# Will this change to a Trainium2 kernel pass its check?

The kernel runs 4 model parts in a row (aimv2, gmlpb, mamba370, rnnt) on the 8 cores of one Trainium2 chip. It is written with Tile and Bass and kept as a source tree under src/, which a build step joins into one file. The check builds it, runs it in the instruction-level simulator with the race detector on, and compares the outputs with a reference. The source before the change passes.

## The change

~~~diff
--- a/src/aimv2/front.py
+++ b/src/aimv2/front.py
@@ -126,5 +126,5 @@
             flips = [lambda sec, n=n, step=step: step(sec, self.s[n][:, 0:FREE], self.cs[n]) for n, step in enumerate(own)]
             self.rounds(SPLIT, ROWS + 2, Filler(flips))
 SPLIT = 8
-LAG = 3
+LAG = 2
 
--- a/src/common/stream.py
+++ b/src/common/stream.py
@@ -11,15 +11,22 @@
         self.count, self.gate = 0, None
     def hold(self, gate):
         self.gate = gate
-    def load(self, tile, *pairs):
+    def load(self, tile, *pairs, flight=None):
         env, sync, sem = self.env, self.env.nc.sync, self.sems[self.count % RING]
         with env.tc.tile_critical(name=f"load{self.count}", done={(sem, 16 * len(pairs)): [tile]}):
             if self.gate is not None:
                 sync.wait_ge(self.gate.sem, 1)
-            for out, in_ in pairs:
+            for n, (out, in_) in enumerate(pairs):
+                if flight and n >= flight:
+                    sync.wait_ge(sem, 16 * (n + 1 - flight))
                 sync.dma_start(out=out, in_=in_).then_inc(sem, 16)
         self.count, self.gate = self.count + 1, None
         return tile
+FLIGHT = 3
+def pieces(out, src, n):
+    k = out.shape[1]
+    edges = [k * i // n for i in range(n + 1)]
+    return [(out[:, lo:hi], src[:, lo:hi]) for lo, hi in zip(edges, edges[1:])]
 def tiles(ap, p=128):
     return ap.rearrange("(k p) m -> p k m", p=p)
 
--- a/src/gmlpb/weights.py
+++ b/src/gmlpb/weights.py
@@ -1,7 +1,7 @@
 from src.common import tokens
 from src.common.env import ALU, AXIS_X, BF16, F32
 from src.common.pe import flips, product
-from src.common.stream import tiles
+from src.common.stream import FLIGHT, pieces, tiles
 from src.common.vectors import Columns, rows_of
 from src.gmlpb.config import DIM, FT, HALF, K, OWN, TOKENS, U, WIDE
 TILES = TOKENS // 128
@@ -17,7 +17,7 @@
     src = tiles(env.ins["gmlpb_w_in0"][:])
     if name == "out":
         w = env.keep("g.wout", [OWN, U, DIM], BF16)
-        env.stream.load(w, (w[:], tiles(env.ins["gmlpb_w_out0"][:], OWN)))
+        env.stream.load(w, *pieces(w[:], tiles(env.ins["gmlpb_w_out0"][:], OWN), 4), flight=FLIGHT)
     else:
         lo = {"side": HALF, "main": 0}[name]
         w = env.keep("g.w" + name, [128, K, HALF], BF16)
--- a/src/mamba370/weights.py
+++ b/src/mamba370/weights.py
@@ -1,7 +1,7 @@
 from concourse import bass
 from src.common.env import ACT, ALU, BF16, F32
 from src.common.pe import matmul
-from src.common.stream import tiles
+from src.common.stream import FLIGHT, pieces, tiles
 from src.common.vectors import Columns, rows_of
 from src.mamba370.config import DIM, KJ, KO, OWN_HEADS, T, TAPS, UT, VAL, VT
 FOLDED = (("m.wu", "m.wue", UT * 128), ("m.wz", "m.wze", VAL), ("m.wdt", "m.wdte", OWN_HEADS))
@@ -38,7 +38,8 @@
 def load_out(env, half):
     n = KO // 2
     w = env.tile(f"m.wo{half}", [128, n, DIM], BF16)
-    env.stream.load(w, (w[:], tiles(env.ins["mamba370_w_o"][128 * n * half : 128 * n * (half + 1)])))
+    src = tiles(env.ins["mamba370_w_o"][128 * n * half : 128 * n * (half + 1)])
+    env.stream.load(w, *pieces(w[:], src, 8 if half else 1), flight=FLIGHT)
     env.kept.setdefault("m.wo", []).append(w)
 def diagonals(env):
     vec, table, ident = env["m.vec"], env["m.cols"], env["c.ident"]
--- a/src/rnnt/weights.py
+++ b/src/rnnt/weights.py
@@ -1,6 +1,6 @@
 from src.common.env import BF16
 from src.common.pe import flips
-from src.common.stream import tiles
+from src.common.stream import FLIGHT, pieces, tiles
 from src.common.vectors import Columns, rows_of
 from src.rnnt.config import DIM, GATES, K, SEQS, U, UP
 BIAS = {"b_in": (0, GATES), "b_mup": (GATES, UP), "b_mdown": (GATES + UP, DIM), "b_o": (GATES + UP + DIM, DIM)}
@@ -23,5 +23,5 @@
     shapes = {"w_in": ("r.win", K, GATES), "w_back": ("r.wback", K, GATES), "w_o": ("r.wo", K, DIM), "w_mup": ("r.wup", K, UP), "w_mdown": ("r.wdown", U, DIM)}
     key, k, m = shapes[name]
     t = env.keep(key, [128, k, m], BF16)
-    env.stream.load(t, (t[:], tiles(env.ins["rnnt_" + name][:])))
+    env.stream.load(t, *pieces(t[:], tiles(env.ins["rnnt_" + name][:]), 8 if k > K else 4), flight=2 if name in ("w_mup", "w_mdown") else FLIGHT)
 
--- a/src/schedule.py
+++ b/src/schedule.py
@@ -34,9 +34,9 @@
     norms.constants(env)
     consts.upper(env, 512)
     embed.columns(env)
-    loads.rows(env, 0, 4)
+    loads.rows(env, 0, 3)
     loads.qkv(env)
-    loads.rows(env, 4, 10)
+    loads.rows(env, 3, 10)
     loads.wo(env)
     loads.gate_up(env, 0, 0)
     loads.gate_up(env, 0, 1)
~~~

## Review

The change splits stream loads into several DMAs on one semaphore, lowers LAG and moves one row load. What does src/common/stream.py hold before the change, in particular RING, the semaphores and how the count of a reused semaphore is handled?

~~~text
$ cat -n src/common/stream.py | sed -n '1,60p'
1	RING = 12
2	class Gate:
3	    def __init__(self, env, name):
4	        self.sem = env.tc.alloc_semaphore(f"gate_{name}")
5	    def open(self, sec, engine):
6	        sec.engine(engine).nop().then_inc(self.sem, 1)
7	class Stream:
8	    def __init__(self, env):
9	        self.env = env
10	        self.sems = [env.tc.alloc_semaphore(f"load{n}") for n in range(RING)]
11	        self.count, self.gate = 0, None
12	    def hold(self, gate):
13	        self.gate = gate
14	    def load(self, tile, *pairs):
15	        env, sync, sem = self.env, self.env.nc.sync, self.sems[self.count % RING]
16	        with env.tc.tile_critical(name=f"load{self.count}", done={(sem, 16 * len(pairs)): [tile]}):
17	            if self.gate is not None:
18	                sync.wait_ge(self.gate.sem, 1)
19	            for out, in_ in pairs:
20	                sync.dma_start(out=out, in_=in_).then_inc(sem, 16)
21	        self.count, self.gate = self.count + 1, None
22	        return tile
23	def tiles(ap, p=128):
24	    return ap.rearrange("(k p) m -> p k m", p=p)
~~~

Lines 1 to 24 show a ring of 12 semaphores, one per load by count modulo RING, and a done entry at 16 per pair; they do not show how a reused semaphore is reset. Which pages and lines of docs describe semaphore races and tile_critical with done?

~~~text
$ grep -rnE 'tile_critical|[Ss]emaphore race|race detector|in order|out of order' docs
(library or docs, not printed)
~~~

The docs search pointed to the Tile page's section on critical sections from line 118. How does the Tile page define the done mapping, its thresholds, reuse of a semaphore and waits inside the body?

~~~text
$ cat -n docs/trainium-docs/programming-models/02-tile.md | sed -n '112,172p'
(library or docs, not printed)
~~~

The docs search says nothing yet about a wait for a part of several DMA increments. Which docs lines deal with a wait_ge that several DMAs on one semaphore can satisfy?

~~~text
$ grep -rnE 'SemaphoreRace|same semaphore|partial (count|wait)|one semaphore|intermediate (value|count)' docs
(library or docs, not printed)
~~~

The Tile page says that Tile keeps the tally of a semaphore listed in done from one section to the next and raises a body's constant waits on it by the tally at entry, so ring reuse is handled. The last docs search pointed to 05-dma-engines.md line 152, on an intermediate count with two DMAs in flight. What exactly does that page forbid or allow?

~~~text
$ cat -n docs/trainium-docs/engines/05-dma-engines.md | sed -n '138,160p'
(library or docs, not printed)
~~~

The diff sets LAG from 3 to 2 at the end of src/aimv2/front.py. Where is LAG used there, and which tiles, banks or counters depend on it?

~~~text
$ cat -n src/aimv2/front.py | sed -n '58,130p'
58	            self.copy(e, [cps], [self.ck[g]], self.k[:, at : at + n], ps)
59	        elif e == "act":
60	            self.sec.do(e, [cps], [self.cq[g]], "mul", out=self.q[:, at : at + n], in_=ps, mul=SCALE)
61	        else:
62	            self.sec.do(e, [cps], [self.cq[g]], "tensor_scalar", out=self.q[:, at : at + n], in0=ps, scalar1=SCALE, scalar2=None, op0=ALU.mult)
63	    def group(self, which, g, ps, cps, e):
64	        for i in range(4 * g, 4 * g + WIDTHS[g] // 128):
65	            self.project(which, i, ps, cps)
66	        self.evacuate(which, g, ps, cps, e)
67	    def thirds(self):
68	        third = lambda n, g: self.s[n][:, FREE * g : FREE * (g + 1)]
69	        keys = [(third(0, 0), self.cs[0]), (third(0, 1), self.cs[0]), (third(0, 2), self.cs2[0])]
70	        return keys, (third(1, 0), self.cs[1]), [(third(1, 1), self.cs[1]), (third(1, 2), self.cs2[1]), (third(1, 0), self.cs[1])]
71	    def emit_embed(self):
72	        with Section(self.env, "embed") as self.sec:
73	            self.cells(self.sec)
74	            keys, queries, values = self.thirds()
75	            self.warm()
76	            for i in range(3):
77	                self.square(i)
78	            self.scale(0)
79	            for i in range(ROWS):
80	                if i + 1 < ROWS:
81	                    self.scale(i + 1)
82	                self.flip(i)
83	                if i + 3 < ROWS:
84	                    self.square(i + 3)
85	                self.keep(i)
86	                if i == LAG - 1:
87	                    self.fold()
88	                if i >= LAG:
89	                    self.embed(i - LAG, keys, queries, values)
90	            for i in range(ROWS - LAG, ROWS - 2):
91	                self.embed(i, keys, queries, values)
92	            for i in (ROWS - 2, ROWS - 1):
93	                self.project(1, i, *keys[2])
94	            for g, e in enumerate(("act", "dve", "act")):
95	                self.evacuate(1, g, *keys[g], e)
96	    def embed(self, i, keys, queries, values):
97	        self.project(1, i, *keys[i // 4])
98	        if i < 4:
99	            self.project(0, i, *queries)
100	        self.project(2, i, *values[i // 4])
101	        if i == 3:
102	            self.evacuate(0, 0, *queries, "act")
103	            self.evacuate(2, 0, *values[0], "dve")
104	    def emit(self, filler):
105	        with Section(self.env, "front") as self.sec:
106	            self.cells(self.sec)
107	            _, _, values = self.thirds()
108	            self.scores(0)
109	            self.evacuate(2, 1, *values[1], "act")
110	            for i in (ROWS - 2, ROWS - 1):
111	                self.project(2, i, *values[2])
112	            self.evacuate(2, 2, *values[2], "act")
113	            self.top(0)
114	            self.scores(1)
115	            self.exp(0)
116	            self.group(0, 1, self.t[1], self.ct[1], "act")
117	            self.top(1)
118	            self.exp(1)
119	            self.divide(0)
120	            self.scores(2)
121	            self.group(0, 2, self.t[0], self.ct[0], "dve")
122	            self.rounds(0, SPLIT, filler)
123	    def emit_rest(self, own):
124	        with Section(self.env, "front2") as self.sec:
125	            Attend.cells(self, self.sec)
126	            flips = [lambda sec, n=n, step=step: step(sec, self.s[n][:, 0:FREE], self.cs[n]) for n, step in enumerate(own)]
127	            self.rounds(SPLIT, ROWS + 2, Filler(flips))
128	SPLIT = 8
129	LAG = 3
~~~

Lines 79 to 95 of front.py show that LAG decides at which i fold runs and which row embed takes; 05-dma-engines.md line 152 says that, when two DMAs in flight share a semaphore, a later DMA's engines can help to meet the count awaited for the earlier one. What do fold, flip, keep, square and project read and write in the earlier lines?

~~~text
$ cat -n src/aimv2/front.py | sed -n '1,58p'
1	from src.aimv2.attend import Attend
2	from src.aimv2.config import DIM, FREE, K, ROWS, SCALE, TOKENS, WIDTHS
3	from src.common.env import ACT, ALU, BF16, F32
4	from src.common.filler import Filler
5	from src.common.norms import rstd_column
6	from src.common.pe import flips, matmul, product
7	from src.common.section import Section
8	WARM = 40
9	class Front(Attend):
10	    def __init__(self, env):
11	        super().__init__(env)
12	        self.h = env.keep("a.h", [128, K, TOKENS], BF16)
13	        self.w, self.x = env["a.wqkv"], env["a.x"]
14	        self.xn = [env.tile("a.xn", [128, DIM], BF16) for _ in range(3)]
15	        self.junk = env.tile("a.junk", [128, DIM], BF16)
16	        self.ss = env.tile("a.ss1", [128, ROWS], F32)
17	        self.rstd = env.tile("a.rstd1", [128, ROWS], F32)
18	    def cells(self, sec):
19	        super().cells(sec)
20	        c = sec.part
21	        self.cx = [c(x) for x in self.x]
22	        self.cxn = [c(t) for t in self.xn]
23	        self.cjunk = c(self.junk)
24	        self.css, self.crstd = [c(self.ss) for _ in range(ROWS)], [c(self.rstd) for _ in range(ROWS)]
25	        self.ch = [c(self.h) for _ in range(ROWS)]
26	        self.cws = sec.parts(self.w, K)
27	    def warm(self):
28	        ones, ps = self.env["c.ones"], self.t[1][:, 0:128]
29	        self.sec.pe([self.sec.cell(ones)], [self.ct[1]], [matmul(ps, ones[:], ones[:], True, True) for _ in range(WARM)])
30	    def square(self, i):
31	        ss, rstd = self.ss[:, i : i + 1], self.rstd[:, i : i + 1]
32	        self.sec.do("act", [self.cx[i]], [self.cjunk, self.css[i]], "activation", out=self.junk[:], in_=self.x[i][:], func=ACT.Square, scale=1.0 / 32, accum_out=ss)
33	        rstd_column(self.env, self.sec, rstd, ss, self.css[i], self.crstd[i])
34	    def scale(self, i):
35	        self.sec.do("dve", [self.cx[i], self.crstd[i]], [self.cxn[i % 3]], "tensor_scalar",
36	                    out=self.xn[i % 3][:], in0=self.x[i][:], scalar1=self.rstd[:, i : i + 1], scalar2=None, op0=ALU.mult)
37	    def flip(self, i):
38	        xn, tr = self.xn[i % 3], self.t[i % 2][:].bitcast(BF16).rearrange("p (k t) -> p k t", k=K)
39	        self.sec.pe([self.cxn[i % 3], self.cid], [self.ct[i % 2]], flips([tr[:, k, :] for k in range(K)], [xn[:, k::K] for k in range(K)], self.env["c.ident"][:]))
40	    def keep(self, i):
41	        tr = self.t[i % 2][:].bitcast(BF16).rearrange("p (k t) -> p k t", k=K)
42	        self.sec.do("dve", [self.ct[i % 2]], [self.ch[i]], "tensor_copy", out=self.h[:, :, 128 * i : 128 * (i + 1)], in_=tr)
43	    def fold(self):
44	        g = self.env["a.ga"]
45	        for k in range(K):
46	            self.sec.do("dve", [self.sec.cell(g)], [self.cws[k]], "tensor_scalar", out=self.w[:, :, k, :], in0=self.w[:, :, k, :], scalar1=g[:, k : k + 1], scalar2=None, op0=ALU.mult)
47	    def project(self, which, i, ps, cps):
48	        b = i % 4
49	        out, h, w = ps[:, 128 * b : 128 * (b + 1)], self.h[:, :, 128 * i : 128 * (i + 1)], self.w[:, which]
50	        pairs = [(h[:, k, :], w[:, k, :]) if which == 2 else (w[:, k, :], h[:, k, :]) for k in range(K)]
51	        self.sec.pe([*self.cws, self.ch[i]], [cps], product(out, pairs))
52	    def evacuate(self, which, g, ps, cps, e):
53	        at, n = FREE * g, WIDTHS[g]
54	        ps = ps[:, 0:n]
55	        if which == 2:
56	            self.copy(e, [cps], [self.cv[g]], self.v[:, 4 * g : 4 * g + n // 128, :], ps.rearrange("p (b e) -> p b e", e=128))
57	        elif which == 1:
58	            self.copy(e, [cps], [self.ck[g]], self.k[:, at : at + n], ps)
~~~

front.py imports Section at line 7 and opens the embed section with it at line 72. How does Section in src/common/section.py order engines with its cells, and what do its waits count?

~~~text
$ cat -n src/common/section.py | sed -n '1,80p'
1	LANES = 2
2	ENGINES = {"pe": "tensor", "act": "scalar", "dve": "vector", "pool": "gpsimd", "sp": "sync"}
3	class Cell:
4	    def __init__(self, tile, bank=False):
5	        self.tile, self.bank = tile, bank
6	        self.wrote = None
7	        self.readers = {}
8	class Section:
9	    def __init__(self, env, name):
10	        self.env, self.name = env, name
11	        env.sections += 1
12	        self.lane = env.sections % LANES
13	        self.eng, self.sem, self.count = {}, {}, {}
14	        self.seen = {}
15	        self.cells, self.whole = [], {}
16	        self.done = {}
17	    def engine(self, e):
18	        if e not in self.eng:
19	            self.eng[e] = getattr(self.env.nc, ENGINES[e])
20	            key = (e, self.lane)
21	            if key not in self.env.lanes:
22	                self.env.lanes[key] = self.env.tc.alloc_semaphore(f"steps_{e}{self.lane}")
23	            self.sem[e], self.count[e] = self.env.lanes[key], 0
24	        return self.eng[e]
25	    def __enter__(self):
26	        self.guard = self.env.tc.tile_critical(name=self.name, done=self.done)
27	        self.guard.__enter__()
28	        return self
29	    def __exit__(self, *error):
30	        if error[0] is None:
31	            last = {}
32	            for c in self.cells:
33	                for e, n in (*c.readers.items(), *([c.wrote] if c.wrote else [])):
34	                    key = (id(c.tile), e)
35	                    last[key] = (max(n, last.get(key, (0, None))[0]), c.tile)
36	            for e in self.eng:
37	                self.done.setdefault((self.sem[e], self.count[e]), [])
38	            for (_, e), (n, tile) in last.items():
39	                self.done.setdefault((self.sem[e], n), []).append(tile)
40	        return self.guard.__exit__(*error)
41	    def part(self, tile):
42	        self.cells.append(Cell(tile))
43	        return self.cells[-1]
44	    def parts(self, tile, n):
45	        return [self.part(tile) for _ in range(n)]
46	    def cell(self, tile):
47	        return self._one(tile, False)
48	    def bank(self, tile):
49	        return self._one(tile, True)
50	    def bank_part(self, tile):
51	        self.cells.append(Cell(tile, bank=True))
52	        return self.cells[-1]
53	    def _one(self, tile, bank):
54	        if id(tile) not in self.whole:
55	            self.cells.append(Cell(tile, bank))
56	            self.whole[id(tile)] = self.cells[-1]
57	        return self.whole[id(tile)]
58	    def _wait(self, e, other, count):
59	        if self.seen.get((e, other), 0) < count:
60	            self.eng[e].wait_ge(self.sem[other], count)
61	            self.seen[e, other] = count
62	    def _waits(self, e, reads, writes):
63	        need = {}
64	        for c in (*reads, *writes):
65	            if c.wrote and (c.wrote[0] != e or e != "pe"):
66	                need[c.wrote[0]] = max(need.get(c.wrote[0], 0), c.wrote[1])
67	        for c in (*writes, *(c for c in reads if c.bank)):
68	            for other, n in c.readers.items():
69	                if other != e:
70	                    need[other] = max(need.get(other, 0), n)
71	        for other, n in need.items():
72	            self._wait(e, other, n)
73	    def _note(self, e, reads, writes):
74	        self.count[e] += 1
75	        for c in reads:
76	            c.readers[e] = self.count[e]
77	        for c in writes:
78	            c.wrote, c.readers = (e, self.count[e]), {}
79	    def do(self, e, reads, writes, call, *more, **args):
80	        engine = self.engine(e)
~~~

Section waits in section.py use engine steps, and LAG enters the loop bounds of front.py. The race detector's rule for semaphore waits is not stated in the lines seen so far. Which waits in the library's kernels wait for a multiple of 16?

~~~text
$ grep -rnE 'wait_ge\([^)]*16 ?\*|wait_ge\([^)]*\* ?16|wait_ge\([^)]*DMA_INC' lib/concourse
(library or docs, not printed)
~~~

The search for multiples of 16 pointed to ring_reducescatter.py line 378, a sync wait for b times 16. Does that kernel let two increments of out_sem be outstanding at such a wait?

~~~text
$ cat -n lib/concourse/kernels/custom_comms/ring_reducescatter.py | sed -n '340,415p'
(library or docs, not printed)
~~~

ring_reducescatter.py lines 375 to 378 wait on out_sem[c] for the previous block's write before the next one starts, so that counts do not interleave. Do docs on Bass semaphores state which increments may meet a wait?

~~~text
$ grep -rnE 'increments?.{0,80}(unordered|not ordered|nothing orders|ordered|any order)|(unordered|not ordered|ambiguous).{0,80}(increment|semaphore|wait)|wait.{0,60}(lower|smaller|less) (value|count)' docs
(library or docs, not printed)
~~~

The last search pointed to 05-dma-engines.md line 131, on HWDGE ordering. Does a single issuer's ring order also order the semaphore increments of its DMAs?

~~~text
$ cat -n docs/trainium-docs/engines/05-dma-engines.md | sed -n '129,133p'
(library or docs, not printed)
~~~

Line 131 of 05-dma-engines.md puts an increment behind the earlier writes of its own SDMA engine; that alone does not order whole DMAs across engines. No line read states the detector's rule for a local partial wait. Does the check stop at the partial waits on the load semaphores?

## Verdict

1. The change splits loads of g.wout, m.wo1 and the rnnt weights into 4 or 8 DMAs on one semaphore, with sync waits between, sets LAG to 2 and moves a row load.
2. Before, stream.py lines 16 to 20 listed only the load's full count and made no wait inside the body on that semaphore.
3. LAG: front.py lines 79 to 93 still embed rows 0 to ROWS - 3 in order; fold at i 1 precedes embed(0) at i 2, and cws and ch waits cover both (lines 46 and 51). LAG is closed.
4. Consumers wait for the full count, and by the Tile page Tile adds the entry count to a body's constant waits on a listed semaphore, so ring reuse is closed.
5. Sync queue: new waits need only DMAs already issued ahead of them; gates come first. A deadlock is unlikely.
6. Weighing most: at n 3 with flight 3 the wait is 16 while three DMAs, 48 increments, are out; flight 2 gives 16 of 32. 05-dma-engines.md line 152 says that with two DMAs in flight on one semaphore the later one's early completions can fill the count, so increments of different DMAs can meet it. ring_reducescatter.py lines 375 to 378 avoid this. No data depends on it, and the detector's rule was not found: open, weighed as a likely semaphore race.

Forecast: semaphore race.

## The check

~~~text
tile_stack_aimv2_gmlpb_mamba370_rnnt.py: 41 modules, 1906 lines
E   concourse.bass_interp.WorkerRaceCondition: Worker process crashed during simulation: 1 (exit code 1), 2 (exit code 1), 3 (exit code 1), 4 (exit code 1), 5 (exit code 1), 6 (exit code 1), 7 (exit code 1), 8 (exit code 1)
E   Worker 1 raised bass_rust.SemaphoreRace: SP (I-3155) waits for semaphore $112 load11 >= 48, which can be met by SP (I-3151) (incremented it to 48) and also by SP (I-3153) (incremented it to 80): on hardware the wait may pass after either.
E   (The other workers' errors are in this exception's `raised`, and on stderr.)
1 failed
~~~

## Finding the cause

The run stopped with SemaphoreRace on load11 for a wait of 48 that increments to 48 and to 80 can meet, so the partial wait is what the detector refuses. Which loads are in mamba370/weights.py?

~~~text
$ cat -n src/mamba370/weights.py | sed -n '22,46p'
22	    ident = env.keep("m.id32", [OWN_HEADS, OWN_HEADS], F32)
23	    nc.gpsimd.memset(ident[:], 0.0)
24	    nc.gpsimd.affine_select(out=ident[:], in_=ident[:], pattern=[[-1, OWN_HEADS]], compare_op=ALU.not_equal, fill=1.0, base=0, channel_multiplier=1)
25	    half = env.keep("m.half", [2, 128], BF16)
26	    nc.gpsimd.memset(half[:], 1.0)
27	    nc.gpsimd.affine_select(out=half[:], in_=half[:], pattern=[[1, 128]], compare_op=ALU.is_ge, fill=0.0, base=0, channel_multiplier=-64)
28	    nc.gpsimd.affine_select(out=half[:], in_=half[:], pattern=[[-1, 128]], compare_op=ALU.is_ge, fill=0.0, base=63, channel_multiplier=64)
29	def load(env):
30	    ins, pid, cols = env.ins, env.pid, UT * 128
31	    wu = env.keep("m.wu", [128, 2 * KJ, cols], BF16)
32	    own = tiles(ins["mamba370_w_u"][:, bass.ds(pid * VAL, VAL)])
33	    env.stream.load(wu, (wu[:, :, 0:VAL], own), (wu[:, :, VAL:], tiles(ins["mamba370_w_u"][:, 2048:2304])))
34	    for key, name, n in (("m.wz", "w_z", VAL), ("m.wdt", "w_dt", OWN_HEADS)):
35	        w = env.keep(key, [128, 2 * KJ, n], BF16)
36	        env.stream.load(w, (w[:], tiles(ins["mamba370_" + name][:])))
37	    env.keep("m.conv", [128, UT, TAPS, 128], BF16)
38	def load_out(env, half):
39	    n = KO // 2
40	    w = env.tile(f"m.wo{half}", [128, n, DIM], BF16)
41	    src = tiles(env.ins["mamba370_w_o"][128 * n * half : 128 * n * (half + 1)])
42	    env.stream.load(w, *pieces(w[:], src, 8 if half else 1), flight=FLIGHT)
43	    env.kept.setdefault("m.wo", []).append(w)
44	def diagonals(env):
45	    vec, table, ident = env["m.vec"], env["m.cols"], env["c.ident"]
46	    half, out = env.keep("m.halfg", [128, 2 * KJ], F32), env["m.conv"]
~~~

The message names a wait on load11 that two DMAs of SP can meet; the ring of stream.py supplies that semaphore. Which other lines of src use the stream's sems, count, RING or FLIGHT, so that a load may take several ring semaphores?

~~~text
$ grep -rnE '\.sems\b|stream\.count|RING\b|FLIGHT|flight|pieces\(|stream\.load' src
src/aimv2/weights.py:12:        env.stream.load(xs[i], (xs[i][:], env.ins["aimv2_x"][128 * i : 128 * (i + 1), :]))
src/aimv2/weights.py:15:    env.stream.load(w, *((w[:, n], env.ins["aimv2_w_" + name][:].rearrange("(p k) m -> p k m", k=K)) for n, name in ((1, "k"), (0, "q"), (2, "v"))))
src/aimv2/weights.py:18:    env.stream.load(w, (w[:], tiles(env.ins["aimv2_w_o"][:])))
src/aimv2/weights.py:22:    env.stream.load(t, (t[:], tiles(env.ins["aimv2_w_" + name][:, lo:hi])))
src/aimv2/weights.py:27:    env.stream.load(w, (w[:], tiles(env.ins["aimv2_w_down"][:])[:, lo:hi]))
src/common/stream.py:1:RING = 12
src/common/stream.py:10:        self.sems = [env.tc.alloc_semaphore(f"load{n}") for n in range(RING)]
src/common/stream.py:14:    def load(self, tile, *pairs, flight=None):
src/common/stream.py:15:        env, sync, sem = self.env, self.env.nc.sync, self.sems[self.count % RING]
src/common/stream.py:20:                if flight and n >= flight:
src/common/stream.py:21:                    sync.wait_ge(sem, 16 * (n + 1 - flight))
src/common/stream.py:25:FLIGHT = 3
src/common/stream.py:26:def pieces(out, src, n):
src/common/exchange.py:14:        (recv,) = self.cc.sems
src/common/exchange.py:29:        cc, (recv,) = self.cc, self.cc.sems
src/common/exchange.py:30:        total = sum(1 for rank in range(1, CORES) for _ in pieces(rank))
src/common/exchange.py:40:                for dest, src in pieces(rank):
src/common/store.py:10:        def pieces(rank):
src/common/store.py:17:            for dest, src in pieces(0):
src/gmlpb/weights.py:4:from src.common.stream import FLIGHT, pieces, tiles
src/gmlpb/weights.py:20:        env.stream.load(w, *pieces(w[:], tiles(env.ins["gmlpb_w_out0"][:], OWN), 4), flight=FLIGHT)
src/gmlpb/weights.py:24:        env.stream.load(w, (w[:], src[:, :, lo : lo + HALF]))
src/gmlpb/weights.py:28:    env.stream.load(raw, (raw[:], tiles(w[:])))
src/mamba370/weights.py:4:from src.common.stream import FLIGHT, pieces, tiles
src/mamba370/weights.py:33:    env.stream.load(wu, (wu[:, :, 0:VAL], own), (wu[:, :, VAL:], tiles(ins["mamba370_w_u"][:, 2048:2304])))
src/mamba370/weights.py:36:        env.stream.load(w, (w[:], tiles(ins["mamba370_" + name][:])))
src/mamba370/weights.py:42:    env.stream.load(w, *pieces(w[:], src, 8 if half else 1), flight=FLIGHT)
src/rnnt/weights.py:3:from src.common.stream import FLIGHT, pieces, tiles
src/rnnt/weights.py:26:    env.stream.load(t, *pieces(t[:], tiles(env.ins["rnnt_" + name][:]), 8 if k > K else 4), flight=2 if name in ("w_mup", "w_mdown") else FLIGHT)
~~~

The run's message does not show how Tile treats a tile listed under several done keys with body waits on each. Does the signature or text in tile_rust.pyi limit the number of listed semaphores or their use in body waits?

~~~text
$ cat -n lib/concourse/tile_rust.pyi | sed -n '845,900p'
(library or docs, not printed)
~~~

The change is now in src/common/stream.py. How do its lines stand now, with the flight wait and the pieces helper?

~~~text
$ cat -n src/common/stream.py | sed -n '1,32p'
1	RING = 12
2	class Gate:
3	    def __init__(self, env, name):
4	        self.sem = env.tc.alloc_semaphore(f"gate_{name}")
5	    def open(self, sec, engine):
6	        sec.engine(engine).nop().then_inc(self.sem, 1)
7	class Stream:
8	    def __init__(self, env):
9	        self.env = env
10	        self.sems = [env.tc.alloc_semaphore(f"load{n}") for n in range(RING)]
11	        self.count, self.gate = 0, None
12	    def hold(self, gate):
13	        self.gate = gate
14	    def load(self, tile, *pairs, flight=None):
15	        env, sync, sem = self.env, self.env.nc.sync, self.sems[self.count % RING]
16	        with env.tc.tile_critical(name=f"load{self.count}", done={(sem, 16 * len(pairs)): [tile]}):
17	            if self.gate is not None:
18	                sync.wait_ge(self.gate.sem, 1)
19	            for n, (out, in_) in enumerate(pairs):
20	                if flight and n >= flight:
21	                    sync.wait_ge(sem, 16 * (n + 1 - flight))
22	                sync.dma_start(out=out, in_=in_).then_inc(sem, 16)
23	        self.count, self.gate = self.count + 1, None
24	        return tile
25	FLIGHT = 3
26	def pieces(out, src, n):
27	    k = out.shape[1]
28	    edges = [k * i // n for i in range(n + 1)]
29	    return [(out[:, lo:hi], src[:, lo:hi]) for lo, hi in zip(edges, edges[1:])]
30	def tiles(ap, p=128):
31	    return ap.rearrange("(k p) m -> p k m", p=p)
~~~

The message gives an entry count of 32 on load11 if the first partial wait asks for 16 more, which fits two earlier single-DMA loads. How many loads do rows, gate_up and down in aimv2/weights.py issue for each call?

~~~text
$ cat -n src/aimv2/weights.py | sed -n '7,30p'
7	EDGES = [round(HID * n / DOWN) for n in range(DOWN + 1)]
8	def rows(env, first, last):
9	    xs = env.kept.setdefault("a.x", [])
10	    for i in range(first, last):
11	        xs.append(env.tile("a.x", [128, DIM], BF16))
12	        env.stream.load(xs[i], (xs[i][:], env.ins["aimv2_x"][128 * i : 128 * (i + 1), :]))
13	def qkv(env):
14	    w = env.keep("a.wqkv", [128, 3, K, 128], BF16)
15	    env.stream.load(w, *((w[:, n], env.ins["aimv2_w_" + name][:].rearrange("(p k) m -> p k m", k=K)) for n, name in ((1, "k"), (0, "q"), (2, "v"))))
16	def wo(env):
17	    w = env.keep("a.wo", [128, K, DIM], BF16)
18	    env.stream.load(w, (w[:], tiles(env.ins["aimv2_w_o"][:])))
19	def gate_up(env, c, which):
20	    name, lo, hi = ("gate", "up")[which], WIDE * c, min(WIDE * (c + 1), HID * 128)
21	    t = env.tile(f"a.w{name}{c}", [128, K, hi - lo], BF16)
22	    env.stream.load(t, (t[:], tiles(env.ins["aimv2_w_" + name][:, lo:hi])))
23	    env.kept.setdefault("a.chunks", {})[c, which] = t
24	def down(env, n):
25	    lo, hi = EDGES[n], EDGES[n + 1]
26	    w = env.tile(f"a.wdown{n}", [128, hi - lo, DIM], BF16)
27	    env.stream.load(w, (w[:], tiles(env.ins["aimv2_w_down"][:])[:, lo:hi]))
28	    env.kept.setdefault("a.wdown", []).append((w, lo, hi))
~~~

The lines show loads of a single DMA for rows (one load per row), wo, gate_up and down, and one load of three DMAs for qkv; stream.py lines 14 to 24 hold the sole use of the stream's ring in src. Does giving each outstanding piece its own ring semaphore clear the SemaphoreRace on load11?

SemaphoreRace: SP waits for load11 >= 48, yet I-3151, which brings it to 48, and I-3153, which brings it to 80, can both meet it. In src/common/stream.py, lines 19 to 22 start three DMAs on one semaphore and then, at n = 3, wait for 16 * (3 + 1 - 3) = 16 above the entry count. The message's 48 minus 16 gives an entry count of 32. All three increments are outstanding, so the wait does not say that the first DMA has landed. The added flight wait at lines 20 and 21 set this off; before, the body had no wait on its load semaphore. The load is likely g.wout. Each other load with more pieces than its flight has the same wait, so the cure belongs in load.

~~~diff
--- a/src/common/stream.py
+++ b/src/common/stream.py
@@ -12,15 +12,18 @@
     def hold(self, gate):
         self.gate = gate
     def load(self, tile, *pairs, flight=None):
-        env, sync, sem = self.env, self.env.nc.sync, self.sems[self.count % RING]
-        with env.tc.tile_critical(name=f"load{self.count}", done={(sem, 16 * len(pairs)): [tile]}):
+        env, sync, width = self.env, self.env.nc.sync, min(flight or 1, len(pairs))
+        sems = [self.sems[(self.count + n) % RING] for n in range(width)]
+        done = {(sem, 16 * len(pairs[n::width])): [tile] for n, sem in enumerate(sems)}
+        with env.tc.tile_critical(name=f"load{self.count}", done=done):
             if self.gate is not None:
                 sync.wait_ge(self.gate.sem, 1)
             for n, (out, in_) in enumerate(pairs):
+                sem = sems[n % width]
                 if flight and n >= flight:
-                    sync.wait_ge(sem, 16 * (n + 1 - flight))
+                    sync.wait_ge(sem, 16 * (n // flight))
                 sync.dma_start(out=out, in_=in_).then_inc(sem, 16)
-        self.count, self.gate = self.count + 1, None
+        self.count, self.gate = self.count + width, None
         return tile
 FLIGHT = 3
 def pieces(out, src, n):
~~~

The build likely accepts several done keys for one tile, and the SemaphoreRace likely disappears, because each partial wait finds one DMA outstanding on its semaphore. The check likely passes, with at most three or two pieces in flight as the change intended.

~~~text
tile_stack_aimv2_gmlpb_mamba370_rnnt.py: 41 modules, 1909 lines
Relative error of output 0 in the simulator: 3.250e-03
Relative error of output 1 in the simulator: 5.164e-03
Relative error of output 2 in the simulator: 6.905e-03
Relative error of output 3 in the simulator: 8.129e-03
1 passed
~~~

The fix was run again with one part left out at a time (lines of the changed kernel):
- src/common/stream.py:15: needed; without it: E   NameError: name 'sems' is not defined
- src/common/stream.py:20: needed; without it: E   NameError: name 'sem' is not defined
- src/common/stream.py:21: needed; without it: E   concourse.bass_interp.DeadlockException: Deadlock detected!
- src/common/stream.py:23: not needed, the check passes without it.

What is left of the fix, which passes:

~~~diff
--- a/src/common/stream.py
+++ b/src/common/stream.py
@@ -12,13 +12,16 @@
     def hold(self, gate):
         self.gate = gate
     def load(self, tile, *pairs, flight=None):
-        env, sync, sem = self.env, self.env.nc.sync, self.sems[self.count % RING]
-        with env.tc.tile_critical(name=f"load{self.count}", done={(sem, 16 * len(pairs)): [tile]}):
+        env, sync, width = self.env, self.env.nc.sync, min(flight or 1, len(pairs))
+        sems = [self.sems[(self.count + n) % RING] for n in range(width)]
+        done = {(sem, 16 * len(pairs[n::width])): [tile] for n, sem in enumerate(sems)}
+        with env.tc.tile_critical(name=f"load{self.count}", done=done):
             if self.gate is not None:
                 sync.wait_ge(self.gate.sem, 1)
             for n, (out, in_) in enumerate(pairs):
+                sem = sems[n % width]
                 if flight and n >= flight:
-                    sync.wait_ge(sem, 16 * (n + 1 - flight))
+                    sync.wait_ge(sem, 16 * (n // flight))
                 sync.dma_start(out=out, in_=in_).then_inc(sem, 16)
         self.count, self.gate = self.count + 1, None
         return tile
~~~

## Why

In src/common/stream.py the changed load, with flight 3, starts three DMAs on one ring semaphore and has the sync engine wait for 16 above the entry count before the fourth. The run raised SemaphoreRace: SP's wait for load11 >= 48 can be met by I-3151, which brings it to 48, and by I-3153, which brings it to 80. The message names no tile; the load is likely g.wout's. The patch spread a split load's pieces over as many ring semaphores as its flight and fitted the waits; the check then passed with LAG 2 and the moved row load still in place. In these runs a wait inside a load failed with several of its DMAs outstanding on the awaited semaphore, while loads without such a wait, or with one of their DMAs outstanding on it and a wait for the count which that DMA reaches, held.

Read before the verdict: src/common/stream.py:1-60, docs/trainium-docs/programming-models/02-tile.md:112-172, docs/trainium-docs/engines/05-dma-engines.md:138-160, src/aimv2/front.py:58-130, src/aimv2/front.py:1-58, src/common/section.py:1-80, lib/concourse/kernels/custom_comms/ring_reducescatter.py:340-415, docs/trainium-docs/engines/05-dma-engines.md:129-133.
